# Will this change to a Trainium2 kernel pass its check?

The kernel runs 3 model parts in a row (persimmon, moonl, qwen317) on the 8 cores of one Trainium2 chip. It is written with Tile and Bass and kept as a source tree under src/, which a build step joins into one file. The check builds it, runs it in the instruction-level simulator with the race detector on, and compares the outputs with a reference. The source before the change passes.

## The change

~~~diff
--- a/src/common/exchange.py
+++ b/src/common/exchange.py
@@ -38,7 +38,7 @@
         for lo, hi, tile in chunks:
             last = ex.gather(tile[:], own[:, lo * n : hi * n])
     return chunks, last
-def to_rank0(ctx, stream, pieces, whole, behind=None, then=lambda: None):
+def to_rank0(ctx, stream, pieces, whole, behind=None, own=lambda: None, then=lambda: None):
     tc = ctx.tc
     with tc.collective(replica_groups=GROUP, shared_outs=[whole], sems=1, stream=stream) as cc:
         (got,) = cc.sems
@@ -52,22 +52,23 @@
             else:
                 total = sum(bin(get_cc_xor_peer_info(arm.logical + r, r).peer_dma_mask).count("1") for r in range(1, CORES))
                 cc.wait_entry_barrier(synchronizes=[whole])
-                for slot, mine in pieces:
-                    sent.append(ctx.nc.gpsimd.dma_start(out=slot(0), in_=mine))
+                own()
                 cc.wait_inc(got, total * len(pieces), acquire=[whole])
                 then()
             for send in sent if behind is not None else ():
                 order.after(ctx, send, behind, "others have the DMA engines")
 def publish(ctx, name, n, y, blocks, behind=None):
-    count = sum(hi - lo for lo, hi in blocks)
-    whole, at, pieces, stores = ctx.nc.dram_tensor(f"whole_{name}", [count, CORES, OWN, y.shape[-1]], BF), 0, [], []
+    count, half = sum(hi - lo for lo, hi in blocks), y.shape[-1] // 2
+    whole, at, pieces, own, stores = ctx.nc.dram_tensor(f"whole_{name}", [count, CORES, OWN, y.shape[-1]], BF), 0, [], [], []
     for lo, hi in blocks:
-        part = whole[at : at + hi - lo]
-        one = hi - lo == 1
-        pieces.append((lambda rank, part=part, one=one: part[0, rank] if one else part[:, rank], y[OWN * lo : OWN * hi, :]))
-        out, rows, half = ctx.outs[n][128 * lo : 128 * hi, :], part.rearrange("i r j f -> (i r j) f"), y.shape[-1] // 2
-        stores += [(out[:, a : a + half], rows[:, a : a + half]) for a in (0, half)]
+        part, mine = whole[at : at + hi - lo], y[OWN * lo : OWN * hi, :]
+        one, out = hi - lo == 1, ctx.outs[n][128 * lo : 128 * hi, :].rearrange("(i r j) f -> i r j f", r=CORES, j=OWN)
+        pieces.append((lambda rank, part=part, one=one: part[0, rank] if one else part[:, rank], mine))
+        own.append((out[0, 0] if one else out[:, 0], mine))
+        for cols in (slice(0, half), slice(half, 2 * half)):
+            stores.append(tuple(t[:, 1:, :, cols].rearrange("i r j f -> i (r j) f") for t in (out, part)))
         at += hi - lo
     flat = whole[:, :, :, :].rearrange("i r j f -> (i r j) f")
-    to_rank0(ctx, f"publish_{name}", pieces, flat, behind, lambda: [ctx.nc.sync.dma_start(out=out, in_=in_) for out, in_ in stores])
+    copy = lambda pairs: [ctx.nc.sync.dma_start(out=out, in_=in_) for out, in_ in pairs]
+    to_rank0(ctx, f"publish_{name}", pieces, flat, behind, lambda: copy(own), lambda: copy(stores))
 
--- a/src/common/places.py
+++ b/src/common/places.py
@@ -49,7 +49,7 @@
     "k_past": (4, A + 10, W + 106.5, W + 84, W + 110.5), "v_past": (16, W),
     "q_kT": (8, W + 16, A + 24), "q_w_qkv": (16, W + 60), "q_w_o": (8, W + 76),
     "q_x_own": (0.75, A + 9.25), "q_mine": (1 / 32, A + 9), "q_xT_own": (0.375, W + 119), "q_xT": _const(4000, 3072), "q_yT": (0.375, W + 119.5),
-    "q_sqT": (3, W + 121), "q_h": (3, W + 31), "q_part": (1, W + 35), "q_arrived": (8, W + 36), "q_y2": (1, W + 44), "q_one": (0.125, W + 45),
+    "q_sqT": (3, W + 121), "q_h": (4, W + 31), "q_part": (1, W + 35), "q_arrived": (8, W + 36), "q_y2": (1, W + 44), "q_one": (0.125, W + 45),
     "q_qk": (1, W + 45.125), "q_u": (1, W + 46.125), "q_t": (1, W + 28), "q_sq2": (1, W + 29), "q_qkv": (0.75, W + 30),
     "q_qm": (1, A + 10), "q_p": (1, A + 11), "q_pT": (1, A + 12), "q_dot": (0.5, A + 13), "q_fresh": (0.0625, A + 13.5),
     "q_mix": (0.1875, A + 13.625),
--- a/src/qwen317/heads.py
+++ b/src/qwen317/heads.py
@@ -2,11 +2,10 @@
 from src.common.arena import Banks
 from src.common.types import ACT, ALU, BF, F32
 from src.qwen317 import config as c
-from src.qwen317.take import BLOCKS
 def project(ctx, plan):
     ps = Banks(ctx, "q_qkv", [4]).next([c.ROWS, 4, c.HEAD], F32)
     for k in range(c.KT):
-        ctx.nc.tensor.matmul(ps[:], plan.h[:, k % BLOCKS, :], plan.w_qkv[:, k, :], start=k == 0, stop=k == c.KT - 1)
+        ctx.nc.tensor.matmul(ps[:], plan.h[:, k, :], plan.w_qkv[:, k, :], start=k == 0, stop=k == c.KT - 1)
     return ps
 def norm_and_turn(ctx, plan, ps):
     nc, one = ctx.nc, plan.one
--- a/src/qwen317/loads.py
+++ b/src/qwen317/loads.py
@@ -70,7 +70,4 @@
             lo, other = 64 * half, 64 - 64 * half
             nc.vector.scalar_tensor_tensor(plan.table[:, n, 1, lo : lo + 64], raw[:, 1, lo : lo + 64], factor * (2 * half - 1),
                                            raw[:, 2 + n, other : other + 64], ALU.mult, ALU.mult)
-def gain(ctx, plan):
-    for k in range(c.KT):
-        ctx.nc.vector.tensor_scalar_mul(plan.w_qkv[:, k, :], plan.w_qkv[:, k, :], ctx.const.col("qwen317_g_a", k))
 
--- a/src/qwen317/out.py
+++ b/src/qwen317/out.py
@@ -6,6 +6,9 @@
 HALF = 256
 def _quarters():
     return [(a, half, slice(16 - 16 * half, 48 - 16 * half)) for half in range(2) for a in range(4)]
+def prepare(ctx, plan):
+    plan.parts = ctx.tile("q_arrived", [P, CORES, HALF], BF)
+    ctx.nc.gpsimd.memset(plan.parts[:], 0.0)
 def begin(ctx, plan, y1):
     plan.part_ps = Banks(ctx, "q_o", [3]).next([P, HALF], F32)
     for a, half, window in _quarters():
@@ -19,18 +22,17 @@
             lo, at = 512 * a + HALF * half, window.start + 32 * d
             nc.tensor.matmul(ps[32 * a : 32 * a + 32, :], plan.mix[:, at : at + 32], plan.w_o[:, d, lo : lo + HALF],
                              start=False, stop=d == 1 and half == 1)
-    part = ctx.tile("q_part", [P, HALF], BF)
-    nc.scalar.copy(part[:], ps[:])
-    plan.parts = ctx.tile("q_arrived", [P, CORES, HALF], BF)
-    exchange.gather(ctx, "out", plan.parts[:], part[:])
+    plan.part = ctx.tile("q_part", [P, HALF], BF)
+    nc.scalar.copy(plan.part[:], ps[:])
+    exchange.to_rank0(ctx, "out", [(lambda rank: plan.parts[:, rank, :], plan.part[:])], plan.parts[:])
 def store(ctx, plan):
     nc = ctx.nc
     y = Banks(ctx, "q_y2", [0]).next([P, HALF], F32)
     for r in range(CORES):
-        nc.tensor.matmul(y[:], ctx.const.ident[:], plan.parts[:, r, :], start=r == 0, stop=r == CORES - 1)
+        nc.tensor.matmul(y[:], ctx.const.ident[:], plan.parts[:, r, :] if r else plan.part[:], start=r == 0, stop=r == CORES - 1)
     y2 = ctx.tile("q_y2", [P, HALF], BF)
     nc.vector.tensor_copy(y2[:], y[:])
-    for n, (a, half, _) in enumerate(_quarters()):
-        lo, row = 512 * a + HALF * half, 32 * a + 16 * half
-        (nc.sync, nc.scalar)[n % 2].dma_start(out=ctx.outs[2][:, lo : lo + HALF], in_=y2[row : row + 16, :])
+    out = ctx.outs[2].rearrange("b (a h c) -> a h b c", a=4, h=2)
+    for lo, queue in ((0, nc.sync), (2, nc.scalar)):
+        queue.dma_start(out=out[lo : lo + 2], in_=y2[32 * lo : 32 * lo + 64, :])
 
--- a/src/qwen317/take.py
+++ b/src/qwen317/take.py
@@ -22,19 +22,19 @@
     nc.vector.scalar_tensor_tensor(own[:], ps[:], 0.5, plan.residual[:], ALU.mult, ALU.add)
     plan.arrived = exchange.gather(ctx, "take", plan.xT[:], own[:].rearrange("p k b -> p (k b)"))
 def total(ctx, plan):
-    nc, n, half = ctx.nc, BLOCKS * c.BATCH, BLOCKS // 2
+    nc, n = ctx.nc, BLOCKS * c.BATCH
     ps = Banks(ctx, "q_x", [4]).next([P, n], F32)
     for r in range(CORES):
         nc.tensor.matmul(ps[:], ctx.const.ident[:], plan.xT[:, r, :], start=r == 0, stop=r == CORES - 1)
     y = ctx.tile("q_yT", [P, n], BF)
-    plan.h, plan.squares = (ctx.tile(name, [P, BLOCKS, c.ROWS], BF) for name in ("q_h", "q_sqT"))
+    plan.h, plan.squares = ctx.tile("q_h", [P, c.KT, c.ROWS], BF), ctx.tile("q_sqT", [P, BLOCKS, c.ROWS], BF)
     nc.vector.tensor_copy(y[:], ps[:])
-    by_block = y[:].rearrange("p (k b) -> p k b", b=c.BATCH).unsqueeze(2)
-    spread = lambda tile, lo, hi: (tile[:, lo:hi, :].rearrange("p k (r b) -> p k r b", b=c.BATCH),
-                                   by_block[:, lo:hi].broadcast_to([P, hi - lo, c.ROWS // c.BATCH, c.BATCH]))
-    for lo in (0, half):
-        nc.vector.tensor_copy(*spread(plan.h, lo, lo + half))
-    nc.scalar.activation(*spread(plan.squares, 0, BLOCKS), ACT.Square)
+    by_block, times = y[:].rearrange("p (k b) -> p k b", b=c.BATCH), c.ROWS // c.BATCH
+    for k in range(c.KT):
+        nc.vector.tensor_scalar_mul(plan.h[:, k, :].rearrange("p (r b) -> p r b", b=c.BATCH),
+                                    by_block[:, k % BLOCKS, :].unsqueeze(1).broadcast_to([P, times, c.BATCH]), ctx.const.col("qwen317_g_a", k))
+    nc.scalar.activation(plan.squares[:].rearrange("p k (r b) -> p k r b", b=c.BATCH),
+                         by_block.unsqueeze(2).broadcast_to([P, BLOCKS, times, c.BATCH]), ACT.Square)
 def norm(ctx, plan):
     nc, sums = ctx.nc, Banks(ctx, "q_ss", [5]).next([c.ROWS, 1], F32)
     one = plan.one = ctx.tile("q_one", [c.ROWS, 32], F32)
--- a/src/schedule.py
+++ b/src/schedule.py
@@ -81,6 +81,7 @@
         q_loads.turn_keys(ctx, after, quarter, keys[quarter], ring)
     ctx.stage()
     take.prepare(ctx, after, plan.x3_hi, plan.x3_lo)
+    out.prepare(ctx, after)
     ctx.stage()
     ctx.stream.hold(plan.hg_arrived)
     exchange.publish(ctx, "0", 0, plan.y0, [(0, p.TILES)], plan.hg_arrived)
@@ -94,7 +95,6 @@
     m_down.begin(ctx, before)
     with ctx.tc.manual_schedule(engines=ENGINES):
         take.part(ctx, plan, before.hid, before.w_down)
-        q_loads.gain(ctx, plan)
         m_down.tile(ctx, before, 4)
         m_down.tile(ctx, before, 0)
         take.total(ctx, plan)
~~~

## Review

The diff enlarges q_h from 3 to 4 units at W + 31 in src/common/places.py and leaves q_part at W + 35. Which tensors in this file share bytes with q_h and with q_arrived at W + 36, and how are the letters W and A and the unit defined?

~~~text
$ cat -n src/common/places.py | sed -n '1,75p'
1	SBUF_KB = 207.5
2	W, A = 16.5, 145.0
3	def _const(byte, size):
4	    return (size / 1024, byte / 1024)
5	CONST = {
6	    "ident": _const(0, 256), "mask": _const(256, 256), "ones": _const(512, 256), "pick": _const(768, 32),
7	    "first_rows": _const(8096, 4096),
8	    "vec": _const(800, 480), "eps": (32 / 1024, 1280 / 1024, 1312 / 1024), "own16": _const(1344, 32), "own": _const(1376, 192),
9	    "source": _const(9248, 96), "vec_rows": _const(1632, 256), "vec_raw": _const(1888, 256), "pick_i": _const(2848, 1152),
10	    "stats": (160 / 1024, *((2144 + 160 * i) / 1024 for i in range(4))),
11	    "rows": _const(4000, 4096),
12	    "x_own": _const(8096, 4096),
13	    "q_raw": _const(8096, 1024), "own_row": _const(9120, 64), "head": _const(9184, 32), "head_block": _const(9216, 32),
14	    "table": _const(12192, 3072), "swing": _const(15264, 1536),
15	    "m_turn_k": _const(12192, 512), "m_turn_q": _const(12704, 512), "m_cs": _const(13216, 256),
16	    "q_table": _const(13472, 2048), "of_batch": _const(15520, 1024),
17	}
18	PERSIMMON = {
19	    "w_qk_in": (4, *(W + 24 + 4 * n for n in range(4))), "w_v_in": (4, W + 40, W + 44), "w_qkv": (24, W),
20	    "w_o": (16, *(W + 24 + 16 * a for a in range(4))),
21	    "w_up": (16, *(W + 88.5 + 16 * m for m in range(2))),
22	    "w_down": (8, W, W + 8, W + 16, W + 120.5),
23	    "h": (24, A), "b_qkv": (1.5, A + 59.5), "bias": (1.5, W + 124.5), "moments": (1 / 32, 1568 / 1024, 1600 / 1024, 2784 / 1024, 2816 / 1024), "b_col": (1, A + 57),
24	    "x_half": (2, W + 88.5, W + 90.5), "x": (4, *(W + 92.5 + 4 * i for i in range(5))), "n1": (4, *(W + 112.5 + 4 * i for i in range(3))),
25	    "qT": (6, A + 24), "kT": (3, A + 30), "v": (3, A + 33), "sq": (2, A + 36), "qn": (2, A + 38, A + 40), "turned": (1, A + 42, A + 43),
26	    "tmp": (2, A + 44), "p": (1.5, A + 47, A + 48.5, A + 50), "pT": (1.5, A + 51.5, A + 53, A + 54.5),
27	    "one": (1 / 32, *(A + 56 + i / 32 for i in range(15))), "mix_out": (3, A + 56.5), "mix_in": (3, A + 59.5),
28	    "cs": (0.375, A + 46), "gain_swap": (0.125, A + 46.375), "gains": (0.25, A + 46.5), "gain_row": (0.25, A + 46.75),
29	    "shift": (1 / 32, A + 56.5 - 1 / 32), "minus_mean": (1 / 32, A + 46.75), "unit": (0.1875, A + 46.5), "shift_row": (0.75, W + 126.5),
30	    "sq2": (3, A + 51), "x1_hi": (3, A + 56.5), "x1_lo": (3, A + 32), "mean2": (0.375, A + 45), "root2": (0.375, A + 45.375),
31	    "x1": (8, A + 24), "h2": (3, A + 36), "h2_all": (9, A, A + 3, A + 9, A + 15),
32	    "hid": (12, A + 39), "relu": (1.5, A + 51, A + 52.5, A + 54), "y0": (4, A + 51),
33	    "part": (6, A + 56, A + 32), "arrived": (6, *(A + 6 * a for a in range(4))),
34	}
35	MOONL = {
36	    "m_w_q": (54, W + 24), "m_w_kv": (10.5, W + 78),
37	    "m_w_lift": (18, W + 88.5), "m_w_kT": (9, W + 106.5),
38	    "m_w_o": (12, W, W + 12, A + 39),
39	    "m_w_gu": (24, W + 24), "m_w_down": (12, W + 48),
40	    "m_n1": (3, W + 115.5), "m_h": (2, W + 118.5), "m_lat_own": (1, W + 120.5), "m_lat": (5, A), "m_latT": (5, A + 5),
41	    "m_qT": (2, A + 10), "m_rot": (1.5, A + 12), "m_t1": (3, A + 13.5), "m_t2": (3, W + 121.5), "m_rotT": (1, W + 124.5),
42	    "m_qL": (5.75, A + 32), "m_p": (1.25, A + 56, A + 57.25, A + 58.5), "m_pT": (2, A + 18, A + 20), "m_mixL": (5.75, A + 24),
43	    "m_mixT": (2, A + 30), "m_one": (1 / 32, *(A + 55 + i / 32 for i in range(16))), "m_sq": (1, A + 38),
44	    "m_x3": (6, A + 32), "m_h3": (2, A), "m_sqT": (2, A + 2), "m_x3_hi": (2, A + 4), "m_x3_lo": (2, A + 6), "m_root": (0.5, A + 8), "m_h3_all": (7.5, W + 88.5, W + 91, W + 96),
45	    "m_hid": (5, A + 44), "m_th": (1.25, A + 10, A + 11.25), "m_gate": (1.25, A + 12.5, A + 13.75),
46	    "m_part": (3, W + 103.5, W + 88.5, A + 55, A + 58, W + 91.5), "m_arrived": (3, A, A + 3, A + 6, A + 16, A + 19), "m_y1": (3, W + 116),
47	}
48	QWEN = {
49	    "k_past": (4, A + 10, W + 106.5, W + 84, W + 110.5), "v_past": (16, W),
50	    "q_kT": (8, W + 16, A + 24), "q_w_qkv": (16, W + 60), "q_w_o": (8, W + 76),
51	    "q_x_own": (0.75, A + 9.25), "q_mine": (1 / 32, A + 9), "q_xT_own": (0.375, W + 119), "q_xT": _const(4000, 3072), "q_yT": (0.375, W + 119.5),
52	    "q_sqT": (3, W + 121), "q_h": (3, W + 31), "q_part": (1, W + 35), "q_arrived": (8, W + 36), "q_y2": (1, W + 44), "q_one": (0.125, W + 45),
53	    "q_qk": (1, W + 45.125), "q_u": (1, W + 46.125), "q_t": (1, W + 28), "q_sq2": (1, W + 29), "q_qkv": (0.75, W + 30),
54	    "q_qm": (1, A + 10), "q_p": (1, A + 11), "q_pT": (1, A + 12), "q_dot": (0.5, A + 13), "q_fresh": (0.0625, A + 13.5),
55	    "q_mix": (0.1875, A + 13.625),
56	}
57	PLACES = CONST | PERSIMMON | MOONL | QWEN
~~~

The table puts q_h at W+31 to W+34 and the diff widens it to W+35, touching but not crossing q_part at W+35. Both q_arrived (W+36 to W+44) and q_h lie inside m_w_gu (W+24 to W+48), so the early memset of q_arrived and the wider q_h could meet live weights. In src/schedule.py, from the diff's hunk, what stands around out.prepare?

~~~text
$ cat -n src/schedule.py | sed -n '48,125p'
48	    finish = down.run(ctx, plan, lambda a: moonl_begins(ctx, plan, after, a), lambda a: load_ahead(ctx, plan, after, a))
49	    ctx.stage()
50	    return finish, later
51	def load_ahead(ctx, before, plan, a):
52	    if a:
53	        ctx.stream.hold(before.sent[a])
54	        m_loads.o(ctx, plan, a - 1)
55	    if a == 1:
56	        m_loads.turn_lift(ctx, plan)
57	def moonl_begins(ctx, before, plan, a):
58	    plan.y0 = before.y
59	    if a < latent.CHUNKS:
60	        latent.squares(ctx, plan, a)
61	    if a == latent.CHUNKS - 1:
62	        latent.norm(ctx, plan)
63	def moonl(ctx, plan, after, finish_before):
64	    latent.turn_own(ctx, plan)
65	    latent.project(ctx, plan)
66	    with ctx.tc.manual_schedule(engines={mybir.EngineType.PE}):
67	        query.run(ctx, plan, lambda: latent.turn_all(ctx, plan))
68	        finish_before()
69	    ctx.stream.hold(plan.lat_arrived)
70	    keys = [q_loads.keys(ctx, quarter) for quarter in range(4)]
71	    m_loads.gate_up(ctx, plan)
72	    m_loads.down(ctx, plan)
73	    q_loads.weights(ctx, after, "q")
74	    m_attention.run(ctx, plan)
75	    m_attention.lift(ctx, plan)
76	    ctx.stage()
77	    m_oproj.run(ctx, plan)
78	    ctx.stage()
79	    ring = Banks(ctx, "kT", [2, 3])
80	    for quarter in range(4):
81	        q_loads.turn_keys(ctx, after, quarter, keys[quarter], ring)
82	    ctx.stage()
83	    take.prepare(ctx, after, plan.x3_hi, plan.x3_lo)
84	    ctx.stage()
85	    ctx.stream.hold(plan.hg_arrived)
86	    exchange.publish(ctx, "0", 0, plan.y0, [(0, p.TILES)], plan.hg_arrived)
87	    q_loads.weights(ctx, after, "kv")
88	    q_loads.values(ctx, after)
89	    q_loads.output(ctx, after)
90	    m_up.run(ctx, plan)
91	    ctx.stage()
92	def moonl_ends_and_qwen(ctx, before, plan):
93	    ctx.const.log_and_exp(ctx)
94	    m_down.begin(ctx, before)
95	    with ctx.tc.manual_schedule(engines=ENGINES):
96	        take.part(ctx, plan, before.hid, before.w_down)
97	        q_loads.gain(ctx, plan)
98	        m_down.tile(ctx, before, 4)
99	        m_down.tile(ctx, before, 0)
100	        take.total(ctx, plan)
101	        ps = q_heads.project(ctx, plan)
102	        take.norm(ctx, plan)
103	        q_heads.norm_and_turn(ctx, plan, ps)
104	        m_down.send(ctx, before, "m_down", (4, 0), ctx.trigger)
105	        m_down.tile(ctx, before, 1)
106	        m_down.send(ctx, before, "m_down_2", (1,))
107	        q_attention.queries(ctx, plan)
108	        last = m_down.collect(ctx, before, (4,))
109	        s = q_attention.scores(ctx, plan)
110	        q_attention.softmax(ctx, plan, s)
111	        last()
112	        m_down.tile(ctx, before, 2, ("act",))
113	        m_down.tile(ctx, before, 3, ("act",))
114	        m_down.send(ctx, before, "m_down_3", (2, 3))
115	        m_down.collect(ctx, before, (0, 1))()
116	        exchange.publish(ctx, "1_a", 1, before.y, [(0, 2), (4, 5)])
117	        out.begin(ctx, plan, before.y)
118	        q_attention.mix(ctx, plan)
119	        out.send(ctx, plan)
120	        m_down.collect(ctx, before, (2, 3))()
121	        exchange.publish(ctx, "1_b", 1, before.y, [(2, 4)])
122	        warm.pe(ctx, 8, before.w_down[:, 0, :512], 2)
123	        out.store(ctx, plan)
124	def run(ctx):
125	    first, second = Persimmon(), Moonl()
~~~

The diff's out.prepare follows take.prepare at line 83, while m_loads.gate_up at line 71 and m_up.run at line 90 stand on either side of it. Hazard 1: q_arrived takes bytes of m_w_gu before its reader. Hazard 2 is the wider q_h. Hazard 3 is the counts and barriers of to_rank0. Hazard 4 is whether the own pieces are ordered against the stores. Which tiles does src/moonl/up.py read, and through which plan fields?

~~~text
$ cat -n src/moonl/up.py | sed -n '1,50p'
1	from src.common.arena import Banks
2	from src.common.pipeline import Pipeline
3	from src.common.types import ACT, ALU, BF, CORES, F32, OWN, P
4	from src.moonl import config as c
5	RING, SLOTS = 6, 2
6	def run(ctx, plan):
7	    nc, n = ctx.nc, c.MY_TOKENS
8	    plan.hid = ctx.tile("m_hid", [P, c.HT, c.TILES, CORES, OWN], BF)
9	    ring = Banks(ctx, "m_gu", range(2, 2 + RING))
10	    banks = [ring.next([P, 4, n], F32) for _ in range(RING)]
11	    ths, gates = ([ctx.tile(name, [P, 4, n], F32) for _ in range(SLOTS)] for name in ("m_th", "m_gate"))
12	    pairs = [(m, half) for m in range(c.HT) for half in range(2)]
13	    with Pipeline(ctx, "m_up", ("full", "act", "mid", "dve")).section() as s:
14	        for group in (pairs[: RING // 2], *([pair] for pair in pairs[RING // 2 :])):
15	            ys = {}
16	            for m, half in group:
17	                at = pairs.index((m, half))
18	                s.wait("tensor", "dve", at - RING // 2 + 1)
19	                for part in range(2):
20	                    ys[m, half, part] = banks[(2 * at + part) % RING]
21	            for lo, hi, h in plan.hg:
22	                h4 = h[:].rearrange("p r (k t) -> p r k t", t=n)
23	                for (m, half, part), y in ys.items():
24	                    for k in range(lo, hi):
25	                        last = nc.tensor.matmul(y[:], plan.w_gu[:, part, k, 128 * m : 128 * m + 128], h4[:, 4 * half : 4 * half + 4, k - lo, :],
26	                                                start=k == 0, stop=k == c.KT - 1)
27	                    if hi == c.KT:
28	                        full = s.add("full", last)
29	                        _finish(ctx, plan, s, m, half, part, y, full, ths, gates)
30	        s.finish([plan.w_gu, *(h for _, _, h in plan.hg)], "full")
31	        s.finish([plan.hid, *banks, *ths, *gates], "dve")
32	def _finish(ctx, plan, s, m, half, part, y, full, ths, gates):
33	    nc, pair = ctx.nc, s.count["dve"]
34	    th, gate = ths[pair % SLOTS], gates[pair % SLOTS]
35	    if part == 0:
36	        s.wait("act", "full", full)
37	        s.wait("act", "dve", pair - SLOTS + 1)
38	        s.wait("dve", "act", s.add("act", nc.scalar.activation(th[:], y[:], ACT.Tanh, scale=0.5)))
39	        s.add("mid", nc.vector.scalar_tensor_tensor(gate[:], th[:], 1.0, y[:], ALU.add, ALU.mult))
40	        return
41	    out = plan.hid[:, m, :, 4 * half : 4 * half + 4, :].rearrange("p i r j -> p r i j")
42	    g4, u4 = (t.rearrange("p r (i j) -> p r i j", j=OWN) for t in (gate[:], y[:]))
43	    s.wait("dve", "full", full)
44	    s.wait("dve", "mid", s.count["mid"])
45	    for a in range(4):
46	        last = nc.vector.tensor_tensor(out[:, a], g4[:, a], u4[:, a], ALU.mult)
47	    s.add("dve", last)
~~~

The schedule calls out.prepare before m_up.run at line 90. From the names m_w_gu, w_gu, q_arrived and q_h in the table and the diff, where in the whole of src/ is each tile made, and who uses the plan field of the gate and up weights?

~~~text
$ grep -rnE 'w_gu|q_arrived|q_h"|def tile|def release|q_part"|gate_up|def to_rank0|to_rank0\(' src
src/main.py:8:def tile_stack_persimmon_moonl_qwen317_kernel(tc, ins, outs):
src/qwen317/take.py:16:    ps, count = Banks(ctx, "q_part", [1]).next([P, BLOCKS, c.BATCH], F32), hid.shape[1]
src/qwen317/take.py:30:    plan.h, plan.squares = (ctx.tile(name, [P, BLOCKS, c.ROWS], BF) for name in ("q_h", "q_sqT"))
src/qwen317/out.py:22:    part = ctx.tile("q_part", [P, HALF], BF)
src/qwen317/out.py:24:    plan.parts = ctx.tile("q_arrived", [P, CORES, HALF], BF)
src/moonl/down.py:11:def tile(ctx, plan, i, engines=("act", "dve")):
src/moonl/up.py:25:                        last = nc.tensor.matmul(y[:], plan.w_gu[:, part, k, 128 * m : 128 * m + 128], h4[:, 4 * half : 4 * half + 4, k - lo, :],
src/moonl/up.py:30:        s.finish([plan.w_gu, *(h for _, _, h in plan.hg)], "full")
src/moonl/loads.py:19:def gate_up(ctx, plan):
src/moonl/loads.py:20:    plan.w_gu = ctx.tile("m_w_gu", [P, 2, c.KT, c.MY_HIDDEN], BF)
src/moonl/loads.py:21:    ctx.stream.load(plan.w_gu, *((plan.w_gu[:, n], ctx.ins[f"moonl_w_{name}"].rearrange("(k p) c -> p k c", p=P))
src/schedule.py:71:    m_loads.gate_up(ctx, plan)
src/common/ctx.py:10:    def tile(self, name, shape, dtype):
src/common/arena.py:14:    def tile(self, name, shape, dtype):
src/common/places.py:39:    "m_w_gu": (24, W + 24), "m_w_down": (12, W + 48),
src/common/places.py:52:    "q_sqT": (3, W + 121), "q_h": (3, W + 31), "q_part": (1, W + 35), "q_arrived": (8, W + 36), "q_y2": (1, W + 44), "q_one": (0.125, W + 45),
src/common/exchange.py:41:def to_rank0(ctx, stream, pieces, whole, behind=None, then=lambda: None):
src/common/exchange.py:72:    to_rank0(ctx, f"publish_{name}", pieces, flat, behind, lambda: [ctx.nc.sync.dma_start(out=out, in_=in_) for out, in_ in stores])
~~~

Hazard 1 is sharpened: src/moonl/up.py line 25 reads plan.w_gu, made at src/moonl/loads.py line 20, in a call that comes later than out.prepare in the changed schedule. What does ctx.tile do with an older tile on the same bytes: release it, wait for it, or put the new tile elsewhere?

~~~text
$ cat -n src/common/arena.py | sed -n '1,60p'
1	from contextlib import ExitStack
2	from src.common.places import PLACES, SBUF_KB
3	KB = 1024
4	BANK = 2 * KB
5	SIZE = {"bfloat16": 2, "float32": 4}
6	class Arena:
7	    def __init__(self, tc):
8	        self.stack, self.count, self.turns = ExitStack(), 0, {}
9	        self.sb = self.stack.enter_context(tc.sbuf_pool(name="arena", bufs=1))
10	        self.ps = self.stack.enter_context(tc.psum_pool(name="banks", bufs=1))
11	    def _tag(self, name):
12	        self.count += 1
13	        return f"{name}_{self.count}"
14	    def tile(self, name, shape, dtype):
15	        size, *slots = PLACES[name]
16	        turn = self.turns[name] = self.turns.get(name, -1) + 1
17	        offset, need = int(slots[turn % len(slots)] * KB), SIZE[dtype.name]
18	        for n in shape[1:]:
19	            need *= n
20	        assert need <= size * KB and offset + need <= SBUF_KB * KB and offset % 32 == 0, (name, need, size, offset)
21	        return self.sb.tile(shape, dtype, name=name, tag=self._tag(name), offset=offset)
22	    def bank(self, name, shape, dtype, bank):
23	        return self.ps.tile(shape, dtype, name=name, tag=self._tag(name), offset=bank * BANK)
24	    def close(self):
25	        self.stack.close()
26	class Banks:
27	    def __init__(self, ctx, name, banks):
28	        self.mem, self.name, self.banks, self.turn = ctx.mem, name, list(banks), 0
29	    def next(self, shape, dtype):
30	        bank = self.banks[self.turn % len(self.banks)]
31	        self.turn += 1
32	        return self.mem.bank(self.name, shape, dtype, bank)
~~~

Arena.tile, lines 14 to 21, places each tile at an offset taken from its slots in the table, in one pool with a new tag and no explicit release, so the library decides what overlap means. What do the docs say on tiles placed by offset and on overlap?

~~~text
$ grep -rnE 'overlap|evict|stale|released tile|use.after.release|offset=' docs
(library or docs, not printed)
~~~

The grep pointed to docs/trainium-docs/programming-models/02-tile.md, lines 48 to 56, which say that tiles with offsets may overlap and that Tile adds the waits at a tile's first write. Does that page define what happens when an older tile is used after an overlapping newer tile was written, which is the order of the memset and plan.w_gu?

~~~text
$ cat -n docs/trainium-docs/programming-models/02-tile.md | sed -n '44,100p'
(library or docs, not printed)
~~~

The page settles one side: a tile's first write waits for the last use of tiles written earlier on its bytes. The memset must then wait for m_up, so the question from the schedule hunk is what ctx.stage() and the surrounding sections make of this: where in src/ are stage, blocks, critical sections, fences and GpSimd instructions defined or issued?

~~~text
$ grep -rnE 'def stage|tile_critical|tc\.block|add_manual_dep|fence|manual_schedule|priority|gpsimd|ENGINES|def (gather|hold|after)|Pool\b' src
src/qwen317/attention.py:45:    nc.gpsimd.memset(plan.mix[:], 0.0)
src/qwen317/loads.py:36:    g = ctx.nc.gpsimd
src/qwen317/loads.py:64:            small(ctx, raw[:, n, 64 * half : 64 * half + 64], ctx.ins[f"qwen317_{name}"].broadcast_to([c.ROWS, 64]), "gpsimd")
src/qwen317/loads.py:66:        small(ctx, raw[:, 2 + n, :], ctx.ins[f"qwen317_{name}"].unsqueeze(0).broadcast_to([c.ROWS, c.HEAD]), "gpsimd")
src/moonl/attention.py:43:    with ctx.tc.manual_schedule(engines={mybir.EngineType.PE}):
src/moonl/oproj.py:4:from src.common.types import ACT, ALU, BF, ENGINES, F32, P
src/moonl/oproj.py:30:    with ctx.tc.manual_schedule(engines=ENGINES):
src/schedule.py:4:from src.common.types import ENGINES
src/schedule.py:66:    with ctx.tc.manual_schedule(engines={mybir.EngineType.PE}):
src/schedule.py:95:    with ctx.tc.manual_schedule(engines=ENGINES):
src/common/ctx.py:12:    def stage(self):
src/common/stream.py:9:    def hold(self, wait):
src/common/stream.py:14:        with tc.tile_critical(name=f"load_{self.count}", done={(sem, 16 * len(pieces)): [tile]}) as section:
src/common/stream.py:18:            tc.add_manual_dep(section, self.behind.ins.name, _SYNC, reason="the exchange has the DMA engines")
src/common/order.py:5:    ctx.tc.add_manual_dep(later.ins, earlier.ins.name, _NOSYNC, reason=reason)
src/common/order.py:6:def after(ctx, later, earlier, reason):
src/common/order.py:7:    ctx.tc.add_manual_dep(later.ins, earlier.ins.name, _SYNC, reason=reason)
src/common/consts.py:31:        nc.gpsimd.memset(self.ident[:], 1.0)
src/common/consts.py:32:        nc.gpsimd.affine_select(self.ident[:], self.ident[:], pattern=[[-1, P]], compare_op=ALU.is_equal,
src/common/consts.py:38:        g = ctx.nc.gpsimd
src/common/consts.py:42:        g = ctx.nc.gpsimd
src/common/exchange.py:20:    def gather(self, out, in_, pattern="R p f -> S p R f", **sizes):
src/common/exchange.py:24:def gather(ctx, stream, out, in_, pattern="R p f -> S p R f", **sizes):
src/common/exchange.py:34:def gather_chunks(ctx, stream, place, own, n, counts):
src/common/exchange.py:45:        for arm in tc.SwitchCoreId([mybir.EngineType.Pool, mybir.EngineType.SP], n=128):
src/common/exchange.py:56:                    sent.append(ctx.nc.gpsimd.dma_start(out=slot(0), in_=mine))
src/common/types.py:7:ENGINES = {mybir.EngineType.PE, mybir.EngineType.Activation, mybir.EngineType.DVE}
src/common/rotary.py:10:        nc.gpsimd.tensor_tensor(out, t1, t2, ALU.add)
src/common/pipeline.py:13:        self.guard = pipe.ctx.tc.tile_critical(name=f"{pipe.name}_{pipe.sections}", done=self.done)
src/persimmon/down.py:5:from src.common.types import ALU, BF, CORES, ENGINES, F32, OWN, P
src/persimmon/down.py:36:    with Exchange(ctx, [t[:] for t in plan.arrived], "down") as ex, ctx.tc.manual_schedule(engines=ENGINES):
src/persimmon/start.py:55:    turned[0] = turns[0].pool_turn(nc.gpsimd)
src/persimmon/start.py:73:    turned[1] = turns[1].pool_turn(nc.gpsimd)
src/persimmon/ln2.py:4:from src.common.types import ACT, ALU, BF, ENGINES, F32, P
src/persimmon/ln2.py:27:    with ctx.tc.manual_schedule(engines=ENGINES):
src/persimmon/attention.py:4:from src.common.types import BF, CORES, ENGINES, F32, P
src/persimmon/attention.py:48:    with ctx.tc.manual_schedule(engines=ENGINES | {mybir.EngineType.Pool}):
src/persimmon/attention.py:90:                    turned[project.i] = turns.pool_turn(nc.gpsimd)
src/persimmon/loads.py:34:        small(ctx, plan.b_qkv[:, n, :], ctx.ins[f"persimmon_b_{name}"].unsqueeze(0), "gpsimd")
src/persimmon/loads.py:35:    small(ctx, plan.rows[64:65, :], ctx.ins["persimmon_b_down"].unsqueeze(0), "gpsimd")
(44 lines in all)
~~~

The grep placed stage at src/common/ctx.py line 12 but those lines did not show its body; Pool work lies among others in src/common/exchange.py line 45, a core switch. Are the stages hard barriers that could keep the memset before m_up.run?

~~~text
$ grep -rnE . src/common/ctx.py
1:from src.common.arena import Arena
2:from src.common.consts import Consts
3:from src.common.stream import Stream
4:class Ctx:
5:    def __init__(self, tc, ins, outs):
6:        self.tc, self.nc = tc, tc.nc
7:        self.ins, self.outs = {k: v[:] for k, v in ins.items()}, [v[:] for v in outs]
8:        self.mem, self.stream, self.flip = Arena(tc), Stream(self), 0
9:        self.const = Consts(self)
10:    def tile(self, name, shape, dtype):
11:        return self.mem.tile(name, shape, dtype)
12:    def stage(self):
13:        self.tc.no_sync_barrier()
14:    def turn(self):
15:        self.flip ^= 1
16:        return self.flip
~~~

From the diff's hunk in src/common/exchange.py, the count total * len(pieces), the entry barrier and the removed own sends decide hazards 3 and 4. What does each arm of the core switch do?

~~~text
$ cat -n src/common/exchange.py | sed -n '1,73p'
1	from concourse import mybir
2	from concourse.replica_groups import get_cc_xor_peer_info
3	from src.common import order
4	from src.common.types import BF, CORES, GROUP, OWN, P
5	class Exchange:
6	    def __init__(self, ctx, outs, stream):
7	        self.ctx = ctx
8	        self.block = ctx.tc.collective(replica_groups=GROUP, shared_outs=outs, sems=len(outs), stream=stream)
9	    def __enter__(self):
10	        self.handle, self.sent = self.block.__enter__(), 0
11	        return self
12	    def __exit__(self, *error):
13	        return self.block.__exit__(*error)
14	    def _send(self, out, in_, **pattern):
15	        cc, sem = self.handle, self.handle.sems[self.sent]
16	        self.sent += 1
17	        inc = cc.remote_dma_broadcast_einops(out, in_, remote_sem=sem, **pattern)
18	        self.trigger = cc.last_trigger
19	        return cc.wait_inc(sem, inc, acquire=[out])
20	    def gather(self, out, in_, pattern="R p f -> S p R f", **sizes):
21	        return self._send(out, in_, repeat=pattern, sizes=sizes or None)
22	    def scatter(self, out, in_, pattern="R p S f -> S p R f", **sizes):
23	        return self._send(out, in_, rearrange=pattern, sizes=sizes or None)
24	def gather(ctx, stream, out, in_, pattern="R p f -> S p R f", **sizes):
25	    with Exchange(ctx, [out], stream) as ex:
26	        wait = ex.gather(out, in_, pattern, **sizes)
27	    ctx.trigger = ex.trigger
28	    return wait
29	def scatter(ctx, stream, out, in_, pattern="R p S f -> S p R f", **sizes):
30	    with Exchange(ctx, [out], stream) as ex:
31	        wait = ex.scatter(out, in_, pattern, **sizes)
32	    ctx.trigger = ex.trigger
33	    return wait
34	def gather_chunks(ctx, stream, place, own, n, counts):
35	    cuts = [sum(counts[:k]) for k in range(len(counts) + 1)]
36	    chunks = [(lo, hi, ctx.tile(place, [P, CORES, (hi - lo) * n], BF)) for lo, hi in zip(cuts, cuts[1:])]
37	    with Exchange(ctx, [tile[:] for _, _, tile in chunks], stream) as ex:
38	        for lo, hi, tile in chunks:
39	            last = ex.gather(tile[:], own[:, lo * n : hi * n])
40	    return chunks, last
41	def to_rank0(ctx, stream, pieces, whole, behind=None, then=lambda: None):
42	    tc = ctx.tc
43	    with tc.collective(replica_groups=GROUP, shared_outs=[whole], sems=1, stream=stream) as cc:
44	        (got,) = cc.sems
45	        for arm in tc.SwitchCoreId([mybir.EngineType.Pool, mybir.EngineType.SP], n=128):
46	            rank, sent = arm.logical % CORES, []
47	            if rank:
48	                peer = get_cc_xor_peer_info(arm.logical, rank)
49	                for slot, mine in pieces:
50	                    sent.append(cc.remote_dma(slot(rank), mine, remote_sem=got, pid=peer.peer_pid, routing_id=peer.peer_routing_id,
51	                                              dma_engine_mask=peer.peer_dma_mask))
52	            else:
53	                total = sum(bin(get_cc_xor_peer_info(arm.logical + r, r).peer_dma_mask).count("1") for r in range(1, CORES))
54	                cc.wait_entry_barrier(synchronizes=[whole])
55	                for slot, mine in pieces:
56	                    sent.append(ctx.nc.gpsimd.dma_start(out=slot(0), in_=mine))
57	                cc.wait_inc(got, total * len(pieces), acquire=[whole])
58	                then()
59	            for send in sent if behind is not None else ():
60	                order.after(ctx, send, behind, "others have the DMA engines")
61	def publish(ctx, name, n, y, blocks, behind=None):
62	    count = sum(hi - lo for lo, hi in blocks)
63	    whole, at, pieces, stores = ctx.nc.dram_tensor(f"whole_{name}", [count, CORES, OWN, y.shape[-1]], BF), 0, [], []
64	    for lo, hi in blocks:
65	        part = whole[at : at + hi - lo]
66	        one = hi - lo == 1
67	        pieces.append((lambda rank, part=part, one=one: part[0, rank] if one else part[:, rank], y[OWN * lo : OWN * hi, :]))
68	        out, rows, half = ctx.outs[n][128 * lo : 128 * hi, :], part.rearrange("i r j f -> (i r j) f"), y.shape[-1] // 2
69	        stores += [(out[:, a : a + half], rows[:, a : a + half]) for a in (0, half)]
70	        at += hi - lo
71	    flat = whole[:, :, :, :].rearrange("i r j f -> (i r j) f")
72	    to_rank0(ctx, f"publish_{name}", pieces, flat, behind, lambda: [ctx.nc.sync.dma_start(out=out, in_=in_) for out, in_ in stores])
~~~

The stage is tc.no_sync_barrier(), and the diff puts the memset after line 83 and before the stage at line 84, while m_up.run is after that stage. On the exchange, rank 0 waits for its entry barrier and for total times the pieces; rank 0's own DMAs precede the wait. Does the library say no_sync_barrier fixes the scheduling order of instructions on both sides?

~~~text
$ grep -rnE no_sync_barrier docs/trainium-docs
(library or docs, not printed)
~~~

The grep pointed to docs/trainium-docs/programming-models/02-tile.md, among others line 324, which uses the barrier to keep a wait behind an increment traced first, so it likely fixes order across it. That says it only by use. Does the library's own definition state that each instruction traced before is scheduled before each instruction traced after, and how it reports a cycle?

~~~text
$ grep -rnE 'def no_sync_barrier|no.sync barrier|NoSyncBarrier|no_sync_barrier|Deadlock detected' lib/concourse
(library or docs, not printed)
~~~

The grep gave lib/concourse/tile_scheduler.py lines 131 and 145, where the scheduler reports Deadlock detected with slot waits, and only a stub in tile_rust.pyi line 824, so the barrier's full definition was not shown. Page line 324 uses it to fix order. What does the check on the changed kernel report: the cycle between the q_arrived memset and the m_w_gu readers, or another result?

## Verdict

1. The change traces the first write of q_arrived, a GpSimd memset, in out.prepare after src/schedule.py line 83. Before, q_arrived was first made in out.send, line 119.
2. src/common/places.py puts q_arrived at W+36 to W+44, inside m_w_gu at W+24 to W+48. src/common/arena.py line 21 passes that offset to Tile.
3. m_w_gu is requested at schedule line 71 and read by the matmuls at src/moonl/up.py line 25, called at schedule line 90, and listed at up.py line 30. The Tile page, line 48, makes the memset wait for the last use of that older tile.
4. The ctx.stage() at schedule line 84 is tc.no_sync_barrier() (src/common/ctx.py line 13). It stands after the memset and before m_up.run. The page's use at line 324 suggests that it holds trace order; its definition was not read, so this is likely. The memset waits for m_up, the barrier for the memset, m_up for the barrier: a cycle that the scheduler likely reports. This risk weighs most.
5. q_h: W+31 to W+35 ends where q_part begins; q_sqT at W+121 is elsewhere. The other tiles there and their last uses stay open.
6. Counts: exchange.py line 53 sums the bits of the remote senders' DMA masks and line 57 waits for that many per piece; own sends were not in it. The counts are closed on those lines.
7. Publish: the new stores skip rank 0, and own copies write rank 0's rows, so they are disjoint. Access patterns and whether rank 0's slot in q_arrived matters stay open, but the build likely stops first.

Forecast: deadlock.

## The check

~~~text
tile_stack_persimmon_moonl_qwen317.py: 46 modules, 1798 lines
E   concourse.bass_interp.DeadlockException: Deadlock detected!
E   Tile q_arrived_3928 (needed by I-3929, InstMemset from src/qwen317/out.py:11) is waiting for a slot of tag 'q_arrived_520' of pool 'arena' (bufs=1); live tiles on the bytes of that tag's free slots: m_w_gu_3264.
E   If tiles on the same bytes must be live at the same time, give one of them other bytes, for example with offset= or a larger ring window.
Core 0 deadlocked waiting for tile slot q_arrived_3928 (space=SB, bytes=524288, tag=Some("q_arrived_520_arena_95")) in I-3929
(cores stuck: [0]; every core's waits and its program are in check.log)
1 failed
~~~

## Finding the cause

Tile's scheduler reports that q_arrived, needed by the memset at src/qwen317/out.py line 11, waits for bytes of m_w_gu. This fits the cycle in point 4 of the verdict. Does the kernel build and pass once the memset is traced after the last reader of m_w_gu?

The message names q_arrived, needed by the InstMemset at src/qwen317/out.py line 11, and the live tile m_w_gu. src/common/places.py puts q_arrived at W+36 to W+44, within m_w_gu at W+24 to W+48. The out.prepare line that the change added to src/schedule.py after take.prepare traces that memset before m_up.run, whose matmuls at src/moonl/up.py line 25 are the readers of plan.w_gu. Between the two stands one ctx.stage() call, which is tc.no_sync_barrier() and likely keeps the scheduler from taking m_up.run first. The memset waits for the last use of m_w_gu, and that use stands behind the barrier, which stands behind the memset. Tracing out.prepare directly after m_up.run should remove the cycle and still keep the memset ahead of the Qwen part.

~~~diff
--- a/src/schedule.py
+++ b/src/schedule.py
@@ -81,7 +81,6 @@
         q_loads.turn_keys(ctx, after, quarter, keys[quarter], ring)
     ctx.stage()
     take.prepare(ctx, after, plan.x3_hi, plan.x3_lo)
-    out.prepare(ctx, after)
     ctx.stage()
     ctx.stream.hold(plan.hg_arrived)
     exchange.publish(ctx, "0", 0, plan.y0, [(0, p.TILES)], plan.hg_arrived)
@@ -89,6 +88,7 @@
     q_loads.values(ctx, after)
     q_loads.output(ctx, after)
     m_up.run(ctx, plan)
+    out.prepare(ctx, after)
     ctx.stage()
 def moonl_ends_and_qwen(ctx, before, plan):
     ctx.const.log_and_exp(ctx)
~~~

The build likely gets past q_arrived, since the memset now follows the last reader of m_w_gu, and the check likely passes. Among the points left open are the access patterns of the changed stores in src/qwen317/out.py and the ordering of remote writes into q_arrived.

~~~text
tile_stack_persimmon_moonl_qwen317.py: 46 modules, 1798 lines
Relative error of output 0 in the simulator: 4.107e-03
Relative error of output 1 in the simulator: 5.474e-03
Relative error of output 2 in the simulator: 5.837e-03
1 passed
~~~

The fix was run again with one part left out at a time (lines of the changed kernel):
- src/schedule.py:84: needed; without it: E   concourse.bass_interp.DeadlockException: Deadlock detected!
- src/schedule.py:92: needed; without it: E   AttributeError: 'qwen317_plan__Plan' object has no attribute 'parts'. Did you mean: 'part'?

## Why

The change traced the memset of q_arrived (src/qwen317/out.py line 11) right after take.prepare in src/schedule.py. q_arrived lies inside the bytes of m_w_gu, and m_up.run, whose matmuls read plan.w_gu, was traced later, behind one ctx.stage() call. The build stopped with "Deadlock detected!": q_arrived waited for a slot whose bytes the live m_w_gu held. With out.prepare only after m_up.run the check passed; with the early call left in as well, the build deadlocked again. No run kept the early memset without that ctx.stage(), so its part in the cycle is not isolated. To carry away: the build deadlocked where q_arrived's first write was traced before m_w_gu's reader with a stage between them, and the check passed where that write was traced only after the reader.

Read before the verdict: src/common/places.py:1-75, src/schedule.py:48-125, src/moonl/up.py:1-50, src/common/arena.py:1-60, docs/trainium-docs/programming-models/02-tile.md:44-100, src/common/exchange.py:1-73.
